# Will this change to a Trainium2 kernel pass its check?

The kernel runs 3 model parts in a row (gptneo, difft, gpt2xl) on the 8 cores of one Trainium2 chip. It is written with Tile and Bass and kept as a source tree under src/, which a build step joins into one file. The check builds it, runs it in the instruction-level simulator with the race detector on, and compares the outputs with a reference. The source before the change passes.

## The change

~~~diff
--- a/src/gpt2xl/qkv.py
+++ b/src/gpt2xl/qkv.py
@@ -1,3 +1,4 @@
+from src.common.evac import evac
 from src.common.matmul import weights_still
 from src.common.norm import blocks, mean_f32, mean_of, norm, spread
 from src.common.types import ALU, BF16, F32
@@ -32,9 +33,9 @@
                 spots = qz[64 * half : 64 * half + 64, pair, :, :].rearrange("p g (i w) -> p g i w", w=34)[:, :, :, half]
                 nc.vector.tensor_copy(out=spots, in_=qT[64 * half : 64 * half + 64, pair, :].rearrange("p (g i) -> p g i", i=GROUP))
         elif what == "k":
-            nc.vector.tensor_scalar(out=kT[:, pair, :, PAST], in0=bank, scalar1=bias, scalar2=None, op0=ALU.add)
+            evac(ctx, kT[:, pair, :, PAST], bank, bias=bias, on="act")
         else:
-            nc.vector.tensor_scalar(out=vT[:, pair, :], in0=bank, scalar1=bias, scalar2=None, op0=ALU.add)
+            evac(ctx, vT[:, pair, :], bank, bias=bias, on="act")
     def weight(k, m):
         col = "qkv".index(m[0]) * QKV + m[1] * 128
         return ctx.xw["qkv"](k)[:, col : col + 128]
--- a/src/schedule.py
+++ b/src/schedule.py
@@ -59,14 +59,14 @@
 def d_qb(c):
     y0, y1 = Output(c, 0, "g.nat.b", g_config.slots("b"), g_config.D), Output(c, 1, "d.nat.a", d_config.slots("a"), d_config.D)
     main = chain(d_qkv.qkv(c, "b"), x_qkv.qkv(c), y0.turn(c.arena["g.y.b"], y0.width), lazily(lambda: y1.turn(c.arena["d.y.a"], y1.width)))
-    weave(main, (chain(d_finish.finish(c, "a"), x_qkv.first_norm(c)), 5, 1), (d_attn.attention(c, "b"), 5, 2.5))
+    weave(main, (chain(d_finish.finish(c, "a"), x_qkv.first_norm(c)), 8, 1), (d_attn.attention(c, "b"), 5, 2.5))
     sent = output.send(c, "y0b", [y0, y1])
     c.stores.append(("y0b", [y0, y1], sent, [token_tiles(c, 0, g_config.CHUNKS["b"], g_config.OWN), token_tiles(c, 1, d_config.CHUNKS["a"], d_config.OWN)]))
 def d_ab(c):
     x_load.weights_o(c)
     d_oproj.project_whole(c, "b")
 def x_a(c):
-    weave(chain(x_attn.attention(c), x_oproj.project(c)), (d_oproj.middle(c, "b"), 4, 2))
+    weave(chain(x_attn.attention(c), x_oproj.project(c)), (d_oproj.middle(c, "b"), 8, 1.5))
 def d_ub(c):
     c.stream.gate(c.ex["d.h1.b"].exchange.got[1])
     x_load.weights2(c)
~~~

## Review

The change moves the k and v bias adds in src/gpt2xl/qkv.py to evac with on="act" and alters three numbers in two weave calls of src/schedule.py. What do the lines of src/gpt2xl/qkv.py before the change show about tiles, banks and readers?

~~~text
$ cat -n src/gpt2xl/qkv.py | sed -n '1,70p'
1	from src.common.matmul import weights_still
2	from src.common.norm import blocks, mean_f32, mean_of, norm, spread
3	from src.common.types import ALU, BF16, F32
4	from src.gpt2xl.config import B, D, EPS, GROUP, KD, OWN, OWNERS, PAST, QKV, SCALE, ZPITCH
5	def first_norm(ctx):
6	    a, nc, n = ctx.arena, ctx.nc, OWN
7	    x3, h = a.new("x.x3", [128, KD, n], BF16), ctx.ex["x.h0"]
8	    nc.gpsimd.memset(x3[:, KD - 1, :], 0.0)
9	    nc.gpsimd.memset(h.own(0)[:, KD - 1, :], 0.0)
10	    odd = a["d.y.a"][:].rearrange("p k (j two) -> p k j two", two=2)[:, :, :, 1]
11	    nc.vector.tensor_copy(out=x3[:, 0:12, :], in_=odd)
12	    nc.vector.tensor_copy(out=x3[0:64, 12, :], in_=odd[0:64, 0, :])
13	    yield from norm(ctx, h, x3, D, n, EPS, ctx.x("g_a"), ctx.x("b_a"), mean_of(ctx, x3, D, n))
14	    yield True
15	    x3b = a.new("x.x3b", [128, KD, n], F32)
16	    nc.vector.tensor_tensor(out=x3b[:], in0=x3[:], in1=spread(ctx.x("b_o"), n), op=ALU.add)
17	    mean_f32(ctx, a.new("x.mean", [128, n], F32)[:], x3b[:], D, n)
18	def sequences(gathered):
19	    rows = dict(blocks(D))
20	    return lambda k: gathered(k)[0 : rows[k], 0:OWNERS, :]
21	def qkv(ctx):
22	    a, nc = ctx.arena, ctx.nc
23	    qT, vT = a.new("x.qT", [128, 2, B], F32), a.new("x.vT", [128, 2, B], F32)
24	    kT, qz = a["x.kT"], a.new("x.qz", [128, 2, 3, ZPITCH], BF16)
25	    nc.vector.memset(qz[:], 0.0)
26	    def done(m, bank):
27	        what, pair = m
28	        bias = ctx.x(f"b_{what}", pair)
29	        if what == "q":
30	            nc.vector.tensor_scalar(out=qT[:, pair, :], in0=bank, scalar1=bias, scalar2=SCALE, op0=ALU.add, op1=ALU.mult)
31	            for half in range(2):
32	                spots = qz[64 * half : 64 * half + 64, pair, :, :].rearrange("p g (i w) -> p g i w", w=34)[:, :, :, half]
33	                nc.vector.tensor_copy(out=spots, in_=qT[64 * half : 64 * half + 64, pair, :].rearrange("p (g i) -> p g i", i=GROUP))
34	        elif what == "k":
35	            nc.vector.tensor_scalar(out=kT[:, pair, :, PAST], in0=bank, scalar1=bias, scalar2=None, op0=ALU.add)
36	        else:
37	            nc.vector.tensor_scalar(out=vT[:, pair, :], in0=bank, scalar1=bias, scalar2=None, op0=ALU.add)
38	    def weight(k, m):
39	        col = "qkv".index(m[0]) * QKV + m[1] * 128
40	        return ctx.xw["qkv"](k)[:, col : col + 128]
41	    yield from weights_still(ctx, [((what, pair), 128) for what in "qkv" for pair in range(2)], range(KD), weight, sequences(ctx.ex["x.h0"]), B, done, unit=24)
~~~

The opening lines of src/gpt2xl/qkv.py do not show the order of stages, which src/schedule.py sets. What surrounds d_qb and x_a there, and how are weave and chain imported?

~~~text
$ cat -n src/schedule.py | sed -n '1,80p'
1	from src.common import consts, output
2	from src.common.order import chain, lazily, part, run, weave
3	from src.common.output import Output, token_tiles
4	from src.common.shared import open_exchange
5	from src.difft import attn as d_attn, config as d_config, ffn as d_ffn, finish as d_finish, load as d_load, oproj as d_oproj, qkv as d_qkv
6	from src.gpt2xl import attn as x_attn, config as x_config, ffn as x_ffn, load as x_load, oproj as x_oproj, qkv as x_qkv
7	from src.gptneo import attn as g_attn, config as g_config, ffn as g_ffn, finish as g_finish, load as g_load, oproj as g_oproj, qkv as g_qkv
8	def start(c):
9	    g_load.rows(c)
10	    consts.make(c)
11	    g_load.columns(c)
12	    g_qkv.layer_norm(c)
13	    weights = g_load.weights1(c)
14	    run(part(weights, 4))
15	    g_load.more_columns(c)
16	    d_load.small(c)
17	    c.stream.gate(c.ex["g.h0.a"].exchange.got[1])
18	    run(weights)
19	    x_load.small(c)
20	    c.stream.gate(c.ex["g.h0.b"].exchange.got[1])
21	    c.down = g_load.weights_down(c)
22	    run(g_load.weights2(c), g_load.weights_up(c), part(c.down, 2))
23	def prepare(c):
24	    c.g.turn()
25	    yield True
26	    yield from g_load.residual(c)
27	    yield True
28	    d_load.work(c)
29	    yield True
30	    c.x.turn()
31	def g_qa(c):
32	    weave(g_qkv.qkv(c, "a"), (prepare(c), 4, 1))
33	def g_qb(c):
34	    weave(g_qkv.qkv(c, "b"), (chain(g_attn.attention(c, "a"), g_oproj.project(c, "a")), 1, 0.8))
35	    c.stream.gate(c.ex["g.o.a"].exchange.got[1])
36	    run(c.down)
37	def g_ob(c):
38	    d_load.weights1(c)
39	    weave(g_attn.attention(c, "b"), (g_oproj.middle(c, "a"), 1, 1.3))
40	    g_oproj.project_whole(c, "b")
41	def g_fa(c):
42	    weave(chain(g_ffn.up(c, "a"), g_ffn.down(c, "a")), (g_oproj.middle(c, "b"), 9, 2.5), (g_finish.sums(c, "a"), 28, 4))
43	def g_ub(c):
44	    y = Output(c, 0, "g.nat.a", g_config.slots("a"), g_config.D)
45	    weave(g_ffn.up(c, "b"), (chain(g_finish.finish(c, "a"), y.turn(c.arena["g.y.a"], y.width)), 4, 1), (d_qkv.qkv(c, "a"), 11, 1.2))
46	    c.stream.gate(c.ex["d.h0.a"].exchange.got[1])
47	    d_load.weights2(c)
48	    sent = output.send(c, "y0a", [y])
49	    c.stores = [("y0a", [y], sent, [token_tiles(c, 0, g_config.CHUNKS["a"], g_config.OWN)])]
50	def g_db(c):
51	    x_load.raw_keys(c)
52	    weave(g_ffn.down(c, "b"), (chain(d_attn.attention(c, "a"), d_oproj.project(c, "a")), 1, 0.9), (d_oproj.middle(c, "a"), 13, 1), (g_finish.sums(c, "b"), 13, 3))
53	    output.store(c, *c.stores.pop())
54	def d_fa(c):
55	    weave(chain(x_load.keys(c), d_ffn.up(c, "a"), d_ffn.down(c, "a")), (g_finish.finish(c, "b"), 6, 2))
56	    x_load.weights1(c)
57	    c.stream.gate(c.ex["d.h0.b"].exchange.got[1])
58	    x_load.values(c)
59	def d_qb(c):
60	    y0, y1 = Output(c, 0, "g.nat.b", g_config.slots("b"), g_config.D), Output(c, 1, "d.nat.a", d_config.slots("a"), d_config.D)
61	    main = chain(d_qkv.qkv(c, "b"), x_qkv.qkv(c), y0.turn(c.arena["g.y.b"], y0.width), lazily(lambda: y1.turn(c.arena["d.y.a"], y1.width)))
62	    weave(main, (chain(d_finish.finish(c, "a"), x_qkv.first_norm(c)), 5, 1), (d_attn.attention(c, "b"), 5, 2.5))
63	    sent = output.send(c, "y0b", [y0, y1])
64	    c.stores.append(("y0b", [y0, y1], sent, [token_tiles(c, 0, g_config.CHUNKS["b"], g_config.OWN), token_tiles(c, 1, d_config.CHUNKS["a"], d_config.OWN)]))
65	def d_ab(c):
66	    x_load.weights_o(c)
67	    d_oproj.project_whole(c, "b")
68	def x_a(c):
69	    weave(chain(x_attn.attention(c), x_oproj.project(c)), (d_oproj.middle(c, "b"), 4, 2))
70	def d_ub(c):
71	    c.stream.gate(c.ex["d.h1.b"].exchange.got[1])
72	    x_load.weights2(c)
73	    x_load.weights3(c)
74	    output.store(c, *c.stores.pop())
75	    weave(d_ffn.up(c, "b"), (x_oproj.middle(c), 3, 2))
76	def d_db(c):
77	    d_ffn.down_whole(c, "b")
78	def x_f(c):
79	    x_ffn.open_rows(c)
80	    x_ffn.up(c)
~~~

Lines 59-69 of src/schedule.py show d_qb weaving finish and first_norm against the main chain, and x_a weaving x_attn with d_oproj.middle. What do the two numbers of weave mean, and what does True from a generator do?

~~~text
$ cat -n src/common/order.py | sed -n '1,60p'
1	def run(*stages):
2	    for stage in stages:
3	        for _ in stage:
4	            pass
5	def weave(main, *sides):
6	    due = [float(start) for _, start, _ in sides]
7	    open_ = [True] * len(sides)
8	    for unit, _ in enumerate(main, 1):
9	        for n, (stage, _, every) in enumerate(sides):
10	            while open_[n] and unit >= due[n]:
11	                open_[n] = next(stage, None) is not None
12	                due[n] += every
13	    for n, (stage, _, _) in enumerate(sides):
14	        if open_[n]:
15	            run(stage)
16	def chain(*stages):
17	    for stage in stages:
18	        yield from stage
19	def part(stage, units):
20	    for _ in range(units):
21	        if next(stage, None) is None:
22	            return
23	        yield True
24	def lazily(make):
25	    yield from make()
~~~

Lines 21-41 of src/gpt2xl/qkv.py show kT at PAST, vT and the bank are written or read in done, and the diff imports evac from src/common/evac.py. Which engine and which scale and bias operands does evac use when on is "act" and bias is given?

~~~text
$ cat -n src/common/evac.py | sed -n '1,40p'
1	from src.common.types import ACTF, ALU
2	def evac(ctx, out, in_, scale=None, bias=None, on=None):
3	    nc = ctx.nc
4	    if on is None:
5	        ctx.turn += 1
6	        on = "dve" if ctx.turn % 5 in (1, 3) else "act"
7	    if on == "act":
8	        if scale is None and bias is None:
9	            nc.scalar.copy(out=out, in_=in_)
10	        else:
11	            nc.scalar.activation(out=out, in_=in_, func=ACTF.Identity, bias=0.0 if bias is None else bias, scale=1.0 if scale is None else scale)
12	    elif scale is None and bias is None:
13	        nc.vector.tensor_copy(out=out, in_=in_)
14	    elif bias is None:
15	        nc.vector.tensor_scalar_mul(out=out, in0=in_, scalar1=scale)
16	    else:
17	        nc.vector.tensor_scalar(out=out, in0=in_, scalar1=1.0 if scale is None else scale, scalar2=bias, op0=ALU.mult, op1=ALU.add)
~~~

The import on line 1 of src/gpt2xl/qkv.py names src/common/matmul.py for weights_still. How does weights_still take its banks, when does it call done, and when does it yield?

~~~text
$ cat -n src/common/matmul.py | sed -n '1,70p'
1	UNIT = 8
2	def weights_still(ctx, outs, ks, weight, moving, n, done, kind="mm", lead=0, pieces=1, unit=UNIT):
3	    count, ks = 0, list(ks)
4	    cut = len(ks) // pieces
5	    groups = [outs[:lead]] * bool(lead) + [[o] for o in outs[lead:]]
6	    for group in groups:
7	        banks = [ctx.mm(kind) for _ in group]
8	        for piece in range(pieces if len(group) > 1 else 1):
9	            part = ks[piece * cut : (piece + 1) * cut] if len(group) > 1 else ks
10	            for (m, rows), bank in zip(group, banks):
11	                for k in part:
12	                    ctx.nc.tensor.matmul(bank[0:rows, 0:n], lhsT=weight(k, m), rhs=moving(k), start=k == ks[0], stop=k == ks[-1])
13	                    count += 1
14	                    if k != ks[-1] and count % unit == 0:
15	                        yield True
16	                if part[-1] == ks[-1]:
17	                    done(m, bank[0:rows, 0:n])
18	                    if count % unit == 0:
19	                        yield True
20	def tokens_still(ctx, tokens, rows, ks, cols, weight, done):
21	    banks = {c: ctx.mm(kind) for c, _, kind in cols}
22	    for i, k in enumerate(ks):
23	        for c, width, _ in cols:
24	            ctx.nc.tensor.matmul(banks[c][0:rows, 0:width], lhsT=tokens(k), rhs=weight(k, c), start=i == 0, stop=i == len(ks) - 1)
25	        if i % 4 == 3 and i < len(ks) - 1:
26	            yield True
27	    for c, width, _ in cols:
28	        done(c, banks[c][0:rows, 0:width])
29	    yield True
~~~

Lines 5-15 of src/common/order.py show a side starts at its first number and advances once per its second number. Line 61 of src/schedule.py puts d_qkv.qkv for b ahead of x_qkv.qkv in main. How many units does d_qkv.qkv yield and which tiles does it use?

~~~text
$ cat -n src/difft/qkv.py | sed -n '1,60p'
1	from src.common.evac import evac
2	from src.common.matmul import tokens_still
3	from src.common.transpose import turn
4	from src.common.types import ALU, BF16, F32
5	from src.difft.config import CHUNKS, E, KD, OWN, SCALE, T, VE, tokens
6	def rotate(ctx, g, bank):
7	    nc, trig = ctx.nc, ctx.arena["d.trig"]
8	    view = bank.rearrange("p (h two a) -> p h two a", h=4, two=2)
9	    cos = trig[:, 0, g, :].unsqueeze(1).unsqueeze(1).broadcast_to([128, 4, 2, 48])
10	    sin = trig[:, 1, g, :].unsqueeze(1).broadcast_to([128, 4, 48])
11	    by_cos = ctx.work.tile([128, 4, 2, 48], F32, name="by_cos", tag="by_cos", bufs=1)
12	    by_sin = ctx.work.tile([128, 4, 2, 48], F32, name="by_sin", tag="by_sin", bufs=1)
13	    out = ctx.work.tile([128, 4, 2, 48], BF16, name="turned", tag="turned")
14	    nc.vector.tensor_tensor(out=by_cos[:], in0=view, in1=cos, op=ALU.mult)
15	    nc.vector.tensor_tensor(out=by_sin[:, :, 0, :], in0=view[:, :, 1, :], in1=sin, op=ALU.mult)
16	    nc.vector.tensor_tensor(out=by_sin[:, :, 1, :], in0=view[:, :, 0, :], in1=sin, op=ALU.mult)
17	    nc.vector.tensor_tensor(out=out[:, :, 0, :], in0=by_cos[:, :, 0, :], in1=by_sin[:, :, 0, :], op=ALU.subtract)
18	    nc.vector.tensor_tensor(out=out[:, :, 1, :], in0=by_cos[:, :, 1, :], in1=by_sin[:, :, 1, :], op=ALU.add)
19	    return out[:].rearrange("p h two a -> p h (two a)")
20	def qkv(ctx, c):
21	    a, nc = ctx.arena, ctx.nc
22	    if c == "a":
23	        a.new("d.kT", [E, 2, T], BF16)
24	        a.new("d.v", [128, 4, VE], BF16)
25	    qT = a.new(f"d.qT.{c}", [E, 2, tokens(c)], BF16)
26	    rows = a.new(f"d.h0n.{c}", [128, KD, tokens(c)], BF16)
27	    h0 = ctx.ex[f"d.h0.{c}"]
28	    for p in range(h0.pieces):
29	        (k0, k1), view = h0.span(p), h0.received(p)
30	        for j in range(len(CHUNKS[c])):
31	            out = rows[:, k0:k1, j * 128 : (j + 1) * 128].rearrange("p k (r i) -> p r k i", r=8)
32	            (nc.vector.tensor_copy if (j + p) % 2 else nc.scalar.copy)(out=out, in_=view[:, :, :, j * OWN : (j + 1) * OWN])
33	    turned = []
34	    def turn_last():
35	        j, g, heads = turned.pop()
36	        view = turn(ctx, [heads[:, h, :] for h in range(4)], 128, E)
37	        evac(ctx, qT[:, :, j * 128 : (j + 1) * 128], view[:, 0:2, :], scale=SCALE)
38	        evac(ctx, a["d.kT"][:, :, g * 128 : (g + 1) * 128], view[:, 2:4, :])
39	    for j, g in enumerate(CHUNKS[c]):
40	        def done(col, bank):
41	            if col:
42	                evac(ctx, a["d.v"][:, g, :], bank)
43	            else:
44	                turned.append((j, g, rotate(ctx, g, bank)))
45	        for n, _ in enumerate(tokens_still(ctx, lambda k: rows[:, k, j * 128 : (j + 1) * 128], 128, range(KD), [(0, 2 * VE, "mm"), (2 * VE, VE, "mm")],
46	                                           lambda k, col: ctx.dw["qkv"](k)[:, col : col + (VE if col else 2 * VE)], done)):
47	            if n == 0 and j:
48	                turn_last()
49	            yield True
50	    turn_last()
~~~

Line 62 of src/schedule.py delays d_finish.finish for a from unit 5 to unit 8. What does src/difft/finish.py read, write and yield?

~~~text
$ cat -n src/difft/finish.py | sed -n '1,40p'
1	from src.common.types import BF16
2	from src.difft.config import KD, slots
3	def finish(ctx, c):
4	    a, n = ctx.arena, slots(c)
5	    y = a.new(f"d.y.{c}", [128, KD, n], BF16)
6	    yield from ctx.ex[f"d.d.{c}"].sums(y)
7	    ctx.nc.vector.tensor_add(out=y[:], in0=y[:], in1=a[f"d.x1.{c}"][:])
~~~

Line 20 of src/gpt2xl/qkv.py reads the gathered x.h0, the exchange that first_norm passes to norm as h, and src/common/shared.py is imported for exchanges. What does that file show of opening, sums and gathered reads?

~~~text
$ cat -n src/common/shared.py | sed -n '1,80p'
1	from src.common.types import BF16
2	def _tiles(ctx, name, shape, pieces):
3	    size = 2
4	    for s in shape:
5	        size *= s
6	    return [ctx.arena.piece(name, p * size, [128, *shape], BF16) for p in range(pieces)]
7	class Gathered:
8	    def __init__(self, ctx, send, recv, k, n, pieces):
9	        self.ctx, self.pieces, self.per, self.n = ctx, pieces, k // pieces, n
10	        self.mine = _tiles(ctx, send, (self.per, n), pieces)
11	        self.all = _tiles(ctx, recv, (8, self.per * n), pieces)
12	        self.exchange = ctx.mesh.open(recv, self.all)
13	    def own(self, p):
14	        return self.mine[p]
15	    def span(self, p):
16	        return p * self.per, (p + 1) * self.per
17	    def send(self, p):
18	        self.exchange.gather(p, self.mine[p][:].rearrange("p k n -> p (k n)"))
19	    def received(self, p):
20	        self.exchange.wait(self.ctx.nc.vector, p)
21	        return self.all[p][:].rearrange("p r (k n) -> p r k n", n=self.n)
22	    def __call__(self, k):
23	        self.exchange.wait(self.ctx.nc.tensor, k // self.per)
24	        return self.all[k // self.per][:].rearrange("p r (k n) -> p r k n", n=self.n)[:, :, k % self.per, :]
25	class Summed:
26	    def __init__(self, ctx, send, recv, k, n, pieces):
27	        self.ctx, self.pieces, self.per, self.n = ctx, pieces, k // pieces, n
28	        self.parts = _tiles(ctx, send, (8, self.per, n), pieces)
29	        self.all = _tiles(ctx, recv, (8, self.per * n), pieces)
30	        self.exchange = ctx.mesh.open(recv, self.all)
31	    def out(self, d):
32	        return self.parts[d // self.per][:, :, d % self.per, :]
33	    def piece(self, p):
34	        return range(p * self.per, (p + 1) * self.per), self.parts[p]
35	    def filled(self, d):
36	        if d % self.per == self.per - 1:
37	            p = d // self.per
38	            self.exchange.scatter(p, self.parts[p][:].rearrange("p s d n -> p s (d n)"))
39	    def sums(self, y):
40	        for p in range(self.pieces):
41	            out = y[:, p * self.per : (p + 1) * self.per, :].rearrange("p k n -> p (k n)")
42	            self.exchange.wait(self.ctx.nc.vector, p)
43	            add, recv = self.ctx.nc.vector.tensor_add, self.all[p]
44	            add(out=recv[:, 0:4, :], in0=recv[:, 0:4, :], in1=recv[:, 4:8, :])
45	            add(out=recv[:, 0:2, :], in0=recv[:, 0:2, :], in1=recv[:, 2:4, :])
46	            add(out=out, in0=recv[:, 0, :], in1=recv[:, 1, :])
47	            if p < self.pieces - 1:
48	                yield True
49	KINDS = {"tokens": Gathered, "sums": Summed}
50	def open_exchange(ctx, name):
51	    kind, *plan = ctx.plans[name]
52	    ctx.ex[name] = KINDS[kind](ctx, *plan)
~~~

Line 13 of src/gpt2xl/qkv.py yields from norm, and src/common/norm.py is its home. How many units does norm yield, and on which engines are the writes to its output?

~~~text
$ cat -n src/common/norm.py | sed -n '1,60p'
1	from src.common.rsqrt import rsqrt
2	from src.common.types import ACTF, ALU, AXIS, BF16, F32
3	def blocks(count):
4	    return [(k, min(128, count - 128 * k)) for k in range(-(-count // 128))]
5	def spread(column, n):
6	    return column.unsqueeze(2).broadcast_to([column.shape[0], column.shape[1], n])
7	def over_blocks(row, k):
8	    return row.unsqueeze(1).broadcast_to([row.shape[0], k, row.shape[1]])
9	def column_sums(ctx, x, count, n):
10	    bank = ctx.mm("st")[:, 0:n]
11	    todo = blocks(count)
12	    for k, p in todo:
13	        ctx.nc.tensor.matmul(bank, lhsT=ctx.arena["c.ones16"][0:p, :], rhs=x[0:p, k, :], start=k == 0, stop=k == len(todo) - 1)
14	    return bank
15	def parts(count, k0=0, k1=None):
16	    full, rest = divmod(count, 128)
17	    k1 = full + bool(rest) if k1 is None else k1
18	    return [(128, slice(k0, min(k1, full)))] + ([(rest, slice(full, full + 1))] if rest and k1 > full else [])
19	def rsqrt_of(ctx, sums, count, eps):
20	    return rsqrt(ctx, sums, eps, 1.0 / count)
21	def mean_of(ctx, x16, count, n, plus=None):
22	    mean = ctx.small.tile([128, n], F32, name="mean", tag="mean", bufs=2)
23	    sums = column_sums(ctx, x16, count, n)
24	    if plus is None:
25	        ctx.nc.vector.tensor_scalar_mul(out=mean[:], in0=sums, scalar1=1.0 / count)
26	    else:
27	        ctx.nc.vector.scalar_tensor_tensor(out=mean[:], in0=sums, scalar=1.0 / count, in1=plus, op0=ALU.mult, op1=ALU.add)
28	    return mean
29	def norm(ctx, out, x, count, n, eps, gain, bias=None, mean=None):
30	    nc, k = ctx.nc, -(-count // 128)
31	    c = x
32	    if mean is not None:
33	        c = ctx.sums.tile([128, k, n], F32, name="centred", tag="centred")
34	        for p, ks in parts(count):
35	            nc.vector.tensor_tensor(out=c[0:p, ks, :], in0=x[0:p, ks, :], in1=over_blocks(mean[0:p, :], ks.stop - ks.start), op=ALU.subtract)
36	    sq = ctx.sums.tile([128, k, n], BF16, name="squares", tag="squares")
37	    for p, ks in parts(count):
38	        nc.scalar.activation(out=sq[0:p, ks, :], in_=c[0:p, ks, :], func=ACTF.Square)
39	    yield True
40	    r = rsqrt_of(ctx, column_sums(ctx, sq, count, n), count, eps)
41	    scaled = c if mean is not None else ctx.sums.tile([128, k, n], F32, name="scaled", tag="centred")
42	    for piece in range(out.pieces):
43	        k0, k1 = out.span(piece)
44	        for p, ks in parts(count, k0, k1):
45	            own = out.own(piece)[0:p, ks.start - k0 : ks.stop - k0, :]
46	            part = scaled[0:p, ks, :]
47	            nc.vector.tensor_tensor(out=part, in0=c[0:p, ks, :], in1=over_blocks(r[0:p, :], ks.stop - ks.start), op=ALU.mult)
48	            nc.vector.tensor_tensor(out=own if bias is None else part, in0=part, in1=spread(gain[0:p, ks], n), op=ALU.mult)
49	            if bias is not None:
50	                nc.vector.tensor_tensor(out=own, in0=part, in1=spread(bias[0:p, ks], n), op=ALU.add)
51	        out.send(piece)
52	def mean_f32(ctx, out, x, count, n):
53	    nc = ctx.nc
54	    total = ctx.small.tile([128, n], F32, name="block_sum", tag="block_sum", bufs=2)
55	    nc.vector.tensor_reduce(out=total[:], in_=x.rearrange("p k n -> p n k"), axis=AXIS.X, op=ALU.add)
56	    bank = ctx.mm("st")[:, 0:n]
57	    nc.tensor.matmul(bank, lhsT=ctx.arena["c.ones"][:], rhs=total[:], start=True, stop=True)
58	    nc.vector.tensor_scalar_mul(out=out, in0=bank, scalar1=1.0 / count)
~~~

Line 5 of src/difft/qkv.py imports CHUNKS and KD from src/difft/config.py. Which chunks, tiles and stages does that file hold?

~~~text
$ cat -n src/difft/config.py | sed -n '1,50p'
1	T, D, HID, E, VE = 512, 1536, 512, 96, 192
2	KD, KF = D // 128, HID // 128
3	EPS, SCALE, OUT_SCALE, LAM0 = 1e-5, 0.102062073, 0.4, 0.6
4	CHUNKS = {"a": (0,), "b": (1, 2, 3)}
5	OWN = 16
6	def tokens(c):
7	    return 128 * len(CHUNKS[c])
8	def slots(c):
9	    return OWN * len(CHUNKS[c])
10	def first_slot(c):
11	    return OWN if c == "a" else 0
12	_AT = {"a": dict(rd0="d.fa", h01="g.db", o1="d.fa", dn1="d.qb", mid1="d.fa", h0="g.ub", qkv="g.ub", att="g.db", o="g.db", mid="g.db", up="d.fa", dn="d.fa", fin="d.qb", out="d.qb", out1="d.ab"),
13	       "b": dict(rd0="d.ub", h01="d.qb", o1="x.a", dn1="x.f", mid1="d.ub", h0="d.fa", qkv="d.qb", att="d.qb", o="d.ab", mid="x.a", up="d.ub", dn="d.db", fin="x.f", out="end", out1="end")}
14	def _per_chunk(name, size, first, last):
15	    return {f"d.{name}.{c}": (size(c), _AT[c].get(first, first), _AT[c].get(last, last)) for c in CHUNKS}
16	BUFFERS = {
17	    "d.wqkv": (KD * 576 * 2, "g.ob", "d.qb"),
18	    "d.wo": (2 * D * 2, "g.ob", "d.ab"),
19	    "d.wgu": (KD * 2 * HID * 2, "g.ub", "d.ub"),
20	    "d.wdn": (KF * D * 2, "g.ub", "d.db"),
21	    "d.cols": (24 * 4, "g.qa", "x.a"),
22	    "d.cols.rows": (256, "load", "g.qa"),
23	    "d.raw": (768 + 384, "load", "g.qa"),
24	    "d.trig": (4 * 2 * 48 * 2, "load", "d.qb"),
25	    "d.gh": (VE * 4, "g.qa", "d.ab"),
26	    "d.cut": (4, "g.qa", "d.ab"),
27	    "d.kT": (2 * T * 2, "g.ub", "d.ab"),
28	    "d.v": (4 * VE * 2, "g.ub", "d.ab"),
29	    **_per_chunk("h0s", lambda c: KD * slots(c) * 2, "h0", "h01"),
30	    **_per_chunk("h0", lambda c: KD * tokens(c) * 2, "h0", "qkv"),
31	    **_per_chunk("h0n", lambda c: KD * tokens(c) * 2, "qkv", "qkv"),
32	    **_per_chunk("qT", lambda c: 2 * tokens(c) * 2, "qkv", "att"),
33	    **_per_chunk("mixT", lambda c: 2 * tokens(c) * 2, "att", "o"),
34	    **_per_chunk("so", lambda c: KD * tokens(c) * 2, "o", "o1"),
35	    **_per_chunk("ro", lambda c: KD * tokens(c) * 2, "o", "mid"),
36	    **_per_chunk("yo", lambda c: KD * slots(c) * 2, "mid", "mid"),
37	    **_per_chunk("x1", lambda c: KD * slots(c) * 4, "mid", "fin"),
38	    **_per_chunk("hs", lambda c: KD * slots(c) * 2, "mid", "mid1"),
39	    **_per_chunk("hag", lambda c: KD * tokens(c) * 2, "mid", "up"),
40	    **_per_chunk("hid", lambda c: KF * tokens(c) * 2, "up", "dn"),
41	    **_per_chunk("sd", lambda c: KD * tokens(c) * 2, "rd0", "dn1"),
42	    **_per_chunk("rd", lambda c: KD * tokens(c) * 2, "rd0", "fin"),
43	    **_per_chunk("y", lambda c: KD * slots(c) * 2, "fin", "end"),
44	    **_per_chunk("nat", lambda c: D * 2, "out", "out1"),
45	}
46	EXCHANGES = {}
47	for _c in CHUNKS:
48	    EXCHANGES[f"d.h0.{_c}"] = ("tokens", f"d.h0s.{_c}", f"d.h0.{_c}", KD, slots(_c), 2)
49	    EXCHANGES[f"d.o.{_c}"] = ("sums", f"d.so.{_c}", f"d.ro.{_c}", KD, slots(_c), 2)
50	    EXCHANGES[f"d.h1.{_c}"] = ("tokens", f"d.hs.{_c}", f"d.hag.{_c}", KD, slots(_c), 2)
~~~

Lines 22-24 of src/common/shared.py call the exchange's wait for the tensor engine before x.h0 reads, and lines 39-48 yield once per piece but the last. How many pieces has d.d.a in src/difft/config.py, which fixes the unit where first_norm sends?

~~~text
$ cat -n src/difft/config.py | sed -n '46,56p'
46	EXCHANGES = {}
47	for _c in CHUNKS:
48	    EXCHANGES[f"d.h0.{_c}"] = ("tokens", f"d.h0s.{_c}", f"d.h0.{_c}", KD, slots(_c), 2)
49	    EXCHANGES[f"d.o.{_c}"] = ("sums", f"d.so.{_c}", f"d.ro.{_c}", KD, slots(_c), 2)
50	    EXCHANGES[f"d.h1.{_c}"] = ("tokens", f"d.hs.{_c}", f"d.hag.{_c}", KD, slots(_c), 2)
51	    EXCHANGES[f"d.d.{_c}"] = ("sums", f"d.sd.{_c}", f"d.rd.{_c}", KD, slots(_c), 2)
52	_ALL = ("core_a", "core_b", "hbm")
53	SHARDS = {
54	    **{f"difft_w_{n}": (None, _ALL) for n in ("q", "k", "v", "mgate", "mup")},
55	    "difft_w_o": (_ALL, None),
56	    "difft_w_mdown": (_ALL, None),
~~~

Lines 12-23 of src/common/shared.py open the exchange through ctx.mesh and call its gather and wait, which are unread in src/common/exchange.py. Does a wait traced before the gather raise an assertion, or emit a plain semaphore wait, and what count does it need?

~~~text
$ cat -n src/common/exchange.py | sed -n '1,80p'
1	from contextlib import contextmanager
2	from src.common.types import GROUPS
3	STEPS, SENDS = 8, 14
4	class Exchange:
5	    def __init__(self, mesh, name, tiles):
6	        self.mesh, self.name, self.tiles, self.waited, self.arrived, self.got = mesh, name, tiles, False, {}, {}
7	        ctx = mesh.ctx
8	        self.ready = ctx.tc.alloc_semaphore(f"ready_{name}", fresh=True)
9	        with mesh.section(f"open_{name}", [t[:] for t in tiles]):
10	            signal = ctx.nc.gpsimd.remote_sem_update_broadcast(self.ready, mesh.signalled, release=[t[:] for t in tiles], bir_kernel_barrier=GROUPS if mesh.first else None)
11	        self.all_ready = signal.ins.remote_sem_inc()
12	        mesh.signals += signal.ins.local_sem_inc()
13	        mesh.first = False
14	    def _send(self, piece, send, **pattern):
15	        mesh, tile = self.mesh, self.tiles[piece]
16	        arrived = mesh.ctx.tc.alloc_semaphore(f"got_{self.name}_{piece}", fresh=True)
17	        slot = mesh.slot()
18	        local = mesh.sent[slot]
19	        with mesh.section(f"send_{self.name}_{piece}", [tile[:], send]):
20	            if not self.waited:
21	                mesh.ctx.nc.gpsimd.wait_ge(self.ready, self.all_ready)
22	            go = mesh.ctx.nc.gpsimd.remote_dma_broadcast_einops(tile[:], send, arrived, local, **pattern)
23	        self.waited, self.arrived[piece] = True, (arrived, go.ins.remote_sem_inc())
24	        self.got[piece] = self.arrived[piece]
25	        mesh.counts[slot] += go.ins.local_sem_inc()
26	        mesh.flying.append((mesh.phase, f"{self.name}_{piece}", local, mesh.counts[slot], send))
27	    def scatter(self, piece, send):
28	        self._send(piece, send, rearrange="R p S f -> S p R f")
29	    def gather(self, piece, send):
30	        self._send(piece, send, repeat="R p f -> S p R f")
31	    def wait(self, engine, piece):
32	        if piece in self.arrived:
33	            (sem, count), tile = self.arrived.pop(piece), self.tiles[piece][:]
34	            self.mesh.await_(engine, f"{self.name}_{piece}", sem, count, tile)
35	class Mesh:
36	    def __init__(self, ctx):
37	        self.ctx, self.first, self.count, self.phase, self.flying = ctx, True, 0, 0, []
38	        self.signals, self.signalled = 0, ctx.tc.alloc_semaphore("signalled")
39	        self.ring = [ctx.tc.alloc_semaphore(f"step_{i}") for i in range(STEPS)]
40	        self.sent, self.counts, self.sends = [ctx.tc.alloc_semaphore(f"sent_{i}") for i in range(SENDS)], [0] * SENDS, 0
41	    def _step(self):
42	        self.count += 1
43	        return self.ring[self.count % STEPS]
44	    def slot(self):
45	        self.sends += 1
46	        slot = self.sends % SENDS
47	        while any(f[2] is self.sent[slot] for f in self.flying):
48	            self.retire(1)
49	        return slot
50	    @contextmanager
51	    def section(self, name, tensors):
52	        step = self._step()
53	        with self.ctx.tc.tile_critical(name=name, done={(step, 1): tensors}):
54	            yield
55	            self.ctx.nc.gpsimd.nop().then_inc(step, 1)
56	    def await_(self, engine, name, sem, count, tensor):
57	        step = self._step()
58	        with self.ctx.tc.tile_critical(name=f"wait_{name}", done={(step, 1): [tensor]}):
59	            engine.clobber_nop([engine.lower_ap(tensor)])
60	            engine.wait_ge(sem, count).then_inc(step, 1)
61	    def retire(self, count):
62	        for _, name, sem, total, send in self.flying[:count]:
63	            self.await_(self.ctx.nc.gpsimd, f"sent_{name}", sem, total, send)
64	        del self.flying[:count]
65	    def next_phase(self):
66	        self.retire(sum(f[0] < self.phase for f in self.flying))
67	        self.phase += 1
68	    def close(self):
69	        self.retire(len(self.flying))
70	        with self.section("close", []):
71	            self.ctx.nc.gpsimd.wait_ge(self.signalled, self.signals)
72	    def open(self, name, tiles):
73	        return Exchange(self, name.replace(".", "_"), tiles)
~~~

Lines 31-34 of src/common/exchange.py emit a wait just when the piece is in arrived, so no assertion guards a wait traced early. The kind of report for the early x.h0 read stays open. Does the changed kernel stop on that read?

## Verdict

1. The change moves the k and v bias adds to the activation engine (evac.py line 11) and starts two side stages at unit 8: finish plus first_norm in d_qb, middle in x_a.
2. d_qkv b yields 9 units: tokens_still yields at i = 3, i = 7 and the end, for 3 chunks. x_qkv follows from unit 10.
3. Before, with start 5, d.d.a has 2 pieces (difft/config.py line 51), so unit 5 sums piece 0, unit 6 reaches norm's yield, and unit 7 sends x.h0, ahead of x_qkv.
4. Now unit 8 sums piece 0, unit 9 reaches norm's yield, and the send falls in the side step of unit 10. Main goes first in that unit (order.py lines 8-12) and traces 24 matmuls on the gathered x.h0 (unit=24).
5. Gathered.__call__ waits just if the piece is in arrived (exchange.py line 32). Before the send it is not, so those 24 matmuls get no wait on arrival and no cycle forms.
6. This risk weighs most: the gathered x.h0 is read unwritten, or with an earlier tenant's bytes. Other cores' writes are also unordered against it, so a race report is possible; the read likely comes first.
7. Still open: the biases' lifetime, PSUM reuse, and x_a's later middle, which weave still runs to its end within x_a (order.py lines 13-15).

Forecast: bad read.

## The check

~~~text
tile_stack_gptneo_difft_gpt2xl.py: 40 modules, 1501 lines
E   concourse.bass_interp.WorkerFailure: Worker process crashed during simulation: 2 (exit code 1), 3 (exit code 1), 4 (exit code 1), 5 (exit code 1), 7 (exit code 1)
E   Worker 2 raised RuntimeError: Attempt to read data for sbuf tensor x_h_0_4177 (id: 252) accessed memory that's potentially conflicting with
E     - g_sd_b_3072_3090 (debug: Some(OpDebugInfo(OpDebugInfoData { op_name: None, tensorizer_id: None, filename: Some("tile_stack_gptneo_difft_gpt2xl.py"), lineno: Some(60), bass_funcname: Some("common_arena__Arena.piece"), kernel_name: Some("test_tile_stack_gptneo_difft_gpt2xl:timed_kernel"), 
E    [len(self.mem_ids) = 377]
E   caused by RuntimeError: in instruction I-4425: OpDebugInfo(OpDebugInfoData { op_name: None, tensorizer_id: None, filename: Some("tile_stack_gptneo_difft_gpt2xl.py"), lineno: Some(649), bass_funcname: Some("common_matmul__weights_still"), kernel_name: Some("test_tile_stack_gptneo_difft_gpt2xl:timed_kernel"), 
E   (The other workers' errors are in this exception's `raised`, and on stderr.)
1 failed
~~~

## Finding the cause

The run stopped on a read of x_h_0 in weights_still whose bytes were last written through g_sd_b, which answers that the early x.h read fires. Does sending x.h0 by unit 9, with the unit 8 start kept, cure it?

The message names a read of x_h_0 by a matmul of weights_still over bytes written through g_sd_b. d_qkv.qkv for b yields 9 units (3 per chunk, 3 chunks), and x_qkv.qkv begins in unit 10. With the start of the finish and first_norm side moved from 5 to 8 on line 62 of src/schedule.py, unit 8 sums piece 0 of d.d.a, unit 9 reaches the yield of norm, and out.send falls in the side step of unit 10. weave advances main first, so 24 matmuls were traced before the send. Exchange.wait emits a wait just when the piece is in arrived, so these matmuls had none, and the run stopped on such a read.

~~~diff
--- a/src/schedule.py
+++ b/src/schedule.py
@@ -59,7 +59,7 @@
 def d_qb(c):
     y0, y1 = Output(c, 0, "g.nat.b", g_config.slots("b"), g_config.D), Output(c, 1, "d.nat.a", d_config.slots("a"), d_config.D)
     main = chain(d_qkv.qkv(c, "b"), x_qkv.qkv(c), y0.turn(c.arena["g.y.b"], y0.width), lazily(lambda: y1.turn(c.arena["d.y.a"], y1.width)))
-    weave(main, (chain(d_finish.finish(c, "a"), x_qkv.first_norm(c)), 8, 1), (d_attn.attention(c, "b"), 5, 2.5))
+    weave(main, (chain(d_finish.finish(c, "a"), x_qkv.first_norm(c)), 8, 0.5), (d_attn.attention(c, "b"), 5, 2.5))
     sent = output.send(c, "y0b", [y0, y1])
     c.stores.append(("y0b", [y0, y1], sent, [token_tiles(c, 0, g_config.CHUNKS["b"], g_config.OWN), token_tiles(c, 1, d_config.CHUNKS["a"], d_config.OWN)]))
 def d_ab(c):
~~~

The side is due at 8, 8.5 and 9, so unit 8 takes one step and unit 9 takes two, the second of which sends x.h0 before unit 10. The x.h reads then get their wait, and the check likely passes with the activation-engine bias adds and the delayed starts kept.

~~~text
tile_stack_gptneo_difft_gpt2xl.py: 40 modules, 1501 lines
Relative error of output 0 in the simulator: 4.757e-03
Relative error of output 1 in the simulator: 6.747e-03
Relative error of output 2 in the simulator: 8.115e-03
1 passed
~~~

## Why

In src/schedule.py, d_qb's side of d_finish.finish and x_qkv.first_norm was moved from unit 5 to unit 8, one step per unit, so its third step, which sends x.h0, fell in unit 10. weave advances main first, and there x_qkv.qkv had already traced 24 matmuls on the gathered x.h0. Exchange.wait in src/common/exchange.py emits a wait only if the piece is in arrived, which _send fills, so those matmuls got none. The run stopped in weights_still on a read of x_h_0 whose bytes were last written through g_sd_b. Changing only that side's step from 1 to 0.5 put the send in unit 9, and the check passed. In these runs, the x.h0 send traced before x_qkv's first matmul on the gathered x.h0 held (units 7 and 9), and the send traced after 24 of them failed.

Read before the verdict: src/gpt2xl/qkv.py:1-70, src/schedule.py:1-80, src/common/order.py:1-60, src/common/evac.py:1-40, src/common/matmul.py:1-70, src/difft/qkv.py:1-60, src/difft/finish.py:1-40, src/common/shared.py:1-80, src/common/norm.py:1-60, src/difft/config.py:1-50, src/difft/config.py:46-56, src/common/exchange.py:1-80.
